# Will this change to a Trainium2 kernel pass its check?

The kernel runs 3 model parts in a row (swinl, vae, smol135) on the 8 cores of one Trainium2 chip. It is written with Tile and Bass and kept as a source tree under src/, which a build step joins into one file. The check builds it, runs it in the instruction-level simulator with the race detector on, and compares the outputs with a reference. The source before the change passes.

## The change

~~~diff
--- a/src/common/consts.py
+++ b/src/common/consts.py
@@ -46,13 +46,14 @@
 def clear(k):
     k.dve.memset(k.t["vecrows1"], 0.0).then_inc(k.sem("consts.clear"), 1)
 def turn(k, part, bank):
-    rows, first = ROWS[part], part * ROWS[0]
+    rows = ROWS[part]
     k.pe.wait_ge(k.sem("consts"), 2)
     k.pe.wait_ge(*landed(k, (L_EARLY, L_LATE)[part]))
-    out = k.bank16[bank][:, :rows]
-    k.pe.transpose(out, k.t[f"vecrows{part}"][:rows, :], k.t["ident"][:rows, :rows]).then_inc(k.sem("vecs"), 1)
+    k.pe.transpose(k.bank16[bank][:, :rows], k.t[f"vecrows{part}"][:rows, :], k.t["ident"][:rows, :rows]).then_inc(k.sem("vecs"), 1)
+def keep(k, part, bank):
+    rows, first = ROWS[part], part * ROWS[0]
     k.dve.wait_ge(k.sem("vecs"), 2 * part + 1)
-    k.dve.tensor_copy(k.t["vecs"][:, first : first + rows], out).then_inc(k.sem("vecs"), 1)
+    k.dve.tensor_copy(k.t["vecs"][:, first : first + rows], k.bank16[bank][:, :rows]).then_inc(k.sem("vecs"), 1)
 def residual_tiles(k):
     k.dve.wait_ge(k.sem("consts"), 2)
     for tile, n in ((k.t["swinl.addA"], 96), (k.t["swinl.addB"], 64)):
--- a/src/schedule.py
+++ b/src/schedule.py
@@ -27,8 +27,8 @@
 def swinl(k):
     consts.make(k)
     consts.turn(k, 0, 7)
+    qkv.prepare(k)
     ln1.run(k)
-    qkv.prepare(k)
     hand.prepare(k)
     prep.constants(k)
     consts.residual_tiles(k)
@@ -37,6 +37,7 @@
     mixx.send(k, "attn.mixed")
     hand.pads(k)
     consts.turn(k, 1, 5)
+    consts.keep(k, 1, 5)
     wo.run(k)
     ln2.statistics(k)
     query.turn_weights(k)
--- a/src/smol135/plan.py
+++ b/src/smol135/plan.py
@@ -15,7 +15,7 @@
         ("smol.w_dn", [2, 576], BF, "conv2", "sffn"),
     ),
     *stack(
-        191424,
+        191808,
         ("smol.mixrows", [576], BF, "start", "sgather"),
         ("smol.parts", [576], F32, "start", "end"),
     ),
--- a/src/swinl/attn.py
+++ b/src/swinl/attn.py
@@ -24,20 +24,22 @@
         k.pe.wait_ge(k.sem("qkv.dve"), (4, 5, 6)[g])
         k.pe.wait_ge(k.sem("qkv.act"), (2, 4, 6)[g])
     pe.warm(k, k.bank[c.B_S[i % RING_S]][:, c.WIN :])
-    first = 288 - 32 * b
-    k.pe.matmul(out, t["flip"], t["swinl.bias"][:, g, first : first + c.WIN], start=True, stop=False)
-    k.pe.matmul(out, t["swinl.qbd"][:, g, b], t["swinl.kT"][:, g], start=False, stop=True).then_inc(k.sem("attn.scores"), 1)
+    bias, first = t["swinl.bias"][:, g], 288 - 32 * b
+    if i % 2:
+        k.pe.matmul(out[:, :64], t["flip"], bias[:, first + 256 : first + 320], start=True, stop=False, skip_group_check=True)
+        k.pe.matmul(out[:, 64:], t["flip"], bias[:, first : first + 256], start=False, stop=False, skip_group_check=True)
+    else:
+        k.pe.matmul(out, t["flip"], bias[:, first : first + 320], start=True, stop=False, skip_group_check=True)
+    keys = t["swinl.kT"][:, g, :320] if i % 2 else t["swinl.kT"][:, g, 64:]
+    k.pe.matmul(out, t["swinl.qbd"][:, g, b], keys, start=False, stop=True, skip_group_check=True).then_inc(k.sem("attn.scores"), 1)
 def turn(k, q):
-    bank, p = k.bank16[c.B_PT[q % RING_T]], k.t["swinl.p"]
+    bank, p = k.bank16[c.B_PT[q % RING_T]], k.t["swinl.p"].rearrange("p (q two) r -> p q (two r)", two=2)
     if q >= RING_T:
         k.pe.wait_ge(k.sem("attn.copy_act" if (q - RING_T) % 5 in ON_ACT else "attn.copy_dve"), copies(q - RING_T, (q - RING_T) % 5 in ON_ACT))
-    for odd in (0, 1):
-        i = 2 * q + odd
-        k.pe.wait_ge(k.sem("attn.scaled"), i + 1)
-        tile = p[:, i % RING_P]
-        for chunk in (0, 1):
-            k.pe.transpose(bank[:, 256 * chunk + 128 * odd : 256 * chunk + 128 * (odd + 1)], tile[:, 128 * chunk : 128 * (chunk + 1)], k.t["ident"])
-        last = k.pe.transpose(bank[64 * odd : 64 * odd + 64, 512:640], tile[:, 256:320], k.t["ident"])
+    k.pe.wait_ge(k.sem("attn.scaled"), 2 * q + 2)
+    for piece in range(5):
+        cols = slice(128 * piece, 128 * (piece + 1))
+        last = k.pe.transpose(bank[:, cols], p[:, q % (RING_P // 2), cols], k.t["ident"])
     last.then_inc(k.sem("attn.turned"), 1)
 def mix(k, g):
     v, pT, bank = k.t["swinl.v"], k.t["swinl.pT"][:, g % 2], k.bank[c.B_MIX[g % 2]]
@@ -56,13 +58,13 @@
             out = bank[32 * j : 32 * j + 32, : c.WIN]
             if step in (0, 2):
                 chunk = step // 2
-                rhs = pT[:, :, 256 * chunk : 256 * (chunk + 1)].rearrange("p q (o h u) -> p q o h u", o=2, h=4)[:, :, :, j]
+                rhs = pT.rearrange("p q (x u) -> p q x u", u=32)[:, :, 4 * chunk + j : 4 * chunk + j + 13 : 12]
                 lhsT = v[:, chunk, head]
                 out = out.rearrange("p (q o u) -> p q o u", q=5, o=2)
             else:
                 odd = step // 2
                 rows = slice(64 * odd, 64 * odd + 64)
-                rhs = pT[rows, :, 512 + 32 * j : 544 + 32 * j]
+                rhs = pT[rows, :, 256 + 32 * j : 288 + 32 * j]
                 lhsT = v[rows, 2, head]
                 out = out.rearrange("p (q o u) -> p q o u", q=5, o=2)[:, :, odd]
             last = k.pe.matmul(out, lhsT, rhs, start=step == 0, stop=step == 3)
@@ -80,6 +82,8 @@
             scores(k, s)
         if s >= LAG and (s - LAG) % 2 and (s - LAG) // 2 < PAIRS:
             q = (s - LAG) // 2
+            if s > c.TILES:
+                pe.warm(k, k.bank[c.B_S[0]], 2)
             turn(k, q)
             if q % 5 == 0 and q:
                 mix(k, q // 5 - 1)
--- a/src/swinl/ln1.py
+++ b/src/swinl/ln1.py
@@ -1,4 +1,4 @@
-from src.common import norms
+from src.common import consts, norms, pe
 from src.common.consts import vec
 from src.common.dt import ACT, ALU
 from src.common.stream import landed
@@ -24,12 +24,14 @@
         k.pool.wait_ge(stats, 3 * (i + 1))
         norms.rstd(k, rs[:n, i, 0:1], mv[:n, i, 1:2], t["mhalf"][:n, 0:1], c.EPS, power, 2 * (i + 1))
     for i, n in enumerate(c.ROWS):
+        pe.warm(k, k.bank[c.B_Q], 4 if i == 0 else 2)
         k.pe.wait_ge(normed, i + 1)
         for kt in range(c.KT):
             out = k.bank16[kt][:, 128 * i : 128 * i + n]
             last = k.pe.transpose(out, xn[:n, i, 128 * kt : 128 * (kt + 1)], t["ident"][:n, :n])
             if i == 2:
                 last.then_inc(turned, 1)
+    consts.keep(k, 0, c.B_K)
     k.dve.wait_ge(k.sem("vecs"), 2)
     for kt in range(c.KT):
         src, gain, bias = k.bank16[kt][:, : c.WIN], vec(k, "swinl_g_a", kt), vec(k, "swinl_b_a", kt)
--- a/src/swinl/plan.py
+++ b/src/swinl/plan.py
@@ -16,7 +16,7 @@
         ("swinl.xn", [3, 768], BF, "ln1", "qkv"),
         ("swinl.hT", [6, 320], BF, "ln1", "attn"),
         ("swinl.qbd", [3, 10, 128], BF, "start", "attn"),
-        ("swinl.kT", [3, 320], BF, "qkv", "attn"),
+        ("swinl.kT", [3, 384], BF, "qkv", "attn"),
         ("swinl.v", [3, 384], BF, "qkv", "attn"),
         ("swinl.bias", [3, 608], BF, "start", "attn"),
         ("swinl.p", [6, 320], BF, "attn", "attn"),
@@ -31,7 +31,7 @@
         ("swinl.y0", [2, 768], BF, "down", "end"),
     ),
     *stack(
-        166592,
+        166976,
         ("swinl.mixT", [3, 320], BF, "attn", "wo"),
         ("swinl.mixall", [6, 160], BF, "start", "wo"),
         ("swinl.xr", [2, 768], BF, "start", "wo"),
--- a/src/swinl/qkv.py
+++ b/src/swinl/qkv.py
@@ -39,15 +39,16 @@
     last.then_inc(k.sem("qkv.act" if engine is k.act else "qkv.dve"), 1)
 def k_evacuate(k, g, at):
     k.act.wait_ge(k.sem("qkv.pe"), at)
-    out, src = k.t["swinl.kT"][:, g], k.bank[c.B_K][:, : c.WIN]
-    k.act.activation(out, src, ACT.Identity, bias=vec(k, "swinl_b_k", g)).then_inc(k.sem("qkv.act"), 1)
+    kT, src = k.t["swinl.kT"][:, g], k.bank[c.B_K][:, : c.WIN]
+    k.act.activation(kT[:, 64:], src, ACT.Identity, bias=vec(k, "swinl_b_k", g))
+    k.act.activation(kT[:, :64], src[:, 256:], ACT.Identity, bias=vec(k, "swinl_b_k", g)).then_inc(k.sem("qkv.act"), 1)
 def v_evacuate(k):
     k.dve.wait_ge(*landed(k, c.L_BV))
     for i in range(3):
         k.dve.wait_ge(k.sem("qkv.pe"), 3 + i)
         k.dve.tensor_tensor(k.t["swinl.v"][:, i], k.bank[c.B_V[i]][:, : c.HALF], k.t["swinl.bv"], ALU.add).then_inc(k.sem("qkv.dve"), 1)
 def prepare(k):
-    k.pool.memset(k.t["swinl.qbd"], 0.0).then_inc(k.sem("qkv.clear"), 1)
+    k.dve.memset(k.t["swinl.qbd"], 0.0).then_inc(k.sem("qkv.clear"), 1)
 def first(k):
     pe_ = k.pe
     for kt in range(c.KT):
--- a/src/vae/plan.py
+++ b/src/vae/plan.py
@@ -11,7 +11,7 @@
         ("vae.w_kT", [4, 512], BF, "start", "query"),
     ),
     *stack(
-        173504,
+        173888,
         ("vae.x2T", [8, 384], BF, "start", "vattn"),
         ("vae.x2rows", [8, 512], BF, "start", "vattn"),
         ("vae.all1", [8, 32], F32, "start", "gn1"),
~~~

## Review

The diff rewrites scores, turn and mix in src/swinl/attn.py: odd tiles take a rotated key order, each pair of tiles is transposed in five pieces, and kT grows to 384 columns. In lines 1-80 of that file, which waits, rings and column orders do the scores, the transposes and the mix use?

~~~text
$ cat -n src/swinl/attn.py | sed -n '1,80p'
1	from src.common import pe
2	from src.common.dt import ACT, ALU, AX
3	from src.common.stream import landed
4	from src.swinl import config as c
5	from src.swinl import qkv
6	LAG = 4
7	RING_S, RING_P, RING_T = 3, 6, 3
8	PAIRS = c.TILES // 2
9	ON_ACT = (1, 3)
10	LATER = {2: ("q", 1), 4: ("k", 1), 6: ("q", 2), 8: ("k", 2)}
11	def copies(q, on_act):
12	    mine = [p for p in range(5) if (p in ON_ACT) == on_act]
13	    return len(mine) * (q // 5) + sum(p <= q % 5 for p in mine)
14	def run(k):
15	    pe_program(k)
16	    dve_program(k)
17	    act_program(k)
18	def scores(k, i):
19	    g, b = divmod(i, c.BLOCKS)
20	    t, out = k.t, k.bank[c.B_S[i % RING_S]][:, : c.WIN]
21	    if i >= RING_S:
22	        k.pe.wait_ge(k.sem("attn.exp"), i - RING_S + 1)
23	    if b == 0:
24	        k.pe.wait_ge(k.sem("qkv.dve"), (4, 5, 6)[g])
25	        k.pe.wait_ge(k.sem("qkv.act"), (2, 4, 6)[g])
26	    pe.warm(k, k.bank[c.B_S[i % RING_S]][:, c.WIN :])
27	    first = 288 - 32 * b
28	    k.pe.matmul(out, t["flip"], t["swinl.bias"][:, g, first : first + c.WIN], start=True, stop=False)
29	    k.pe.matmul(out, t["swinl.qbd"][:, g, b], t["swinl.kT"][:, g], start=False, stop=True).then_inc(k.sem("attn.scores"), 1)
30	def turn(k, q):
31	    bank, p = k.bank16[c.B_PT[q % RING_T]], k.t["swinl.p"]
32	    if q >= RING_T:
33	        k.pe.wait_ge(k.sem("attn.copy_act" if (q - RING_T) % 5 in ON_ACT else "attn.copy_dve"), copies(q - RING_T, (q - RING_T) % 5 in ON_ACT))
34	    for odd in (0, 1):
35	        i = 2 * q + odd
36	        k.pe.wait_ge(k.sem("attn.scaled"), i + 1)
37	        tile = p[:, i % RING_P]
38	        for chunk in (0, 1):
39	            k.pe.transpose(bank[:, 256 * chunk + 128 * odd : 256 * chunk + 128 * (odd + 1)], tile[:, 128 * chunk : 128 * (chunk + 1)], k.t["ident"])
40	        last = k.pe.transpose(bank[64 * odd : 64 * odd + 64, 512:640], tile[:, 256:320], k.t["ident"])
41	    last.then_inc(k.sem("attn.turned"), 1)
42	def mix(k, g):
43	    v, pT, bank = k.t["swinl.v"], k.t["swinl.pT"][:, g % 2], k.bank[c.B_MIX[g % 2]]
44	    k.pe.wait_ge(k.sem("attn.copy_act"), copies(5 * g + 4, True))
45	    k.pe.wait_ge(k.sem("attn.copy_dve"), copies(5 * g + 4, False))
46	    if g == 0:
47	        k.pe.wait_ge(k.sem("qkv.act"), 6)
48	        k.pe.wait_ge(k.sem("qkv.dve"), 6)
49	    if g == 2:
50	        k.pe.wait_ge(k.sem("attn.mixed"), 1)
51	    for step in range(4):
52	        if step == 3:
53	            k.pe.wait_ge(k.sem("attn.half"), g + 1)
54	        for j in range(4):
55	            head = slice(128 * g + 32 * j, 128 * g + 32 * j + 32)
56	            out = bank[32 * j : 32 * j + 32, : c.WIN]
57	            if step in (0, 2):
58	                chunk = step // 2
59	                rhs = pT[:, :, 256 * chunk : 256 * (chunk + 1)].rearrange("p q (o h u) -> p q o h u", o=2, h=4)[:, :, :, j]
60	                lhsT = v[:, chunk, head]
61	                out = out.rearrange("p (q o u) -> p q o u", q=5, o=2)
62	            else:
63	                odd = step // 2
64	                rows = slice(64 * odd, 64 * odd + 64)
65	                rhs = pT[rows, :, 512 + 32 * j : 544 + 32 * j]
66	                lhsT = v[rows, 2, head]
67	                out = out.rearrange("p (q o u) -> p q o u", q=5, o=2)[:, :, odd]
68	            last = k.pe.matmul(out, lhsT, rhs, start=step == 0, stop=step == 3)
69	        if step == 1:
70	            last.then_inc(k.sem("attn.half"), 1)
71	    last.then_inc(k.sem("attn.mix"), 1)
72	def pe_program(k):
73	    k.pe.wait_ge(k.sem("consts"), 3)
74	    k.pe.wait_ge(*landed(k, c.L_BIAS))
75	    for s in range(c.TILES + LAG + 2):
76	        if s in LATER:
77	            kind, g = LATER[s]
78	            (qkv.q_matmuls if kind == "q" else qkv.k_matmuls)(k, g)
79	        if s < c.TILES:
80	            scores(k, s)
~~~

Lines 1-80 show copy waits and the old pT order, but not the exponential. Hazards: added warm writes against exp reads of B_S[0]; partial start=True in scores; keep split from turn with vecs counts and banks; qbd memset moved to dve; larger kT; ring p. Continuing from line 80: who reads B_S and signals attn.exp, what does each engine wait for, and what runs after turn?

~~~text
$ cat -n src/swinl/attn.py | sed -n '80,140p'
80	            scores(k, s)
81	        if s >= LAG and (s - LAG) % 2 and (s - LAG) // 2 < PAIRS:
82	            q = (s - LAG) // 2
83	            turn(k, q)
84	            if q % 5 == 0 and q:
85	                mix(k, q // 5 - 1)
86	    mix(k, 2)
87	def dve_program(k):
88	    nmx, total, rin = k.t["swinl.nmx"], k.t["swinl.sum"], k.t["swinl.rin"]
89	    for s in range(c.TILES + LAG + 4):
90	        if s < c.TILES:
91	            k.dve.wait_ge(k.sem("attn.scores"), s + 1)
92	            k.dve.tensor_reduce(nmx[:, s : s + 1], k.bank[c.B_S[s % RING_S]][:, : c.WIN], AX.X, ALU.max, negate=True).then_inc(k.sem("attn.max"), 1)
93	        if s in LATER and LATER[s][0] == "q":
94	            qkv.q_evacuate(k, LATER[s][1], k.dve, 4 + 2 * LATER[s][1])
95	        if s % 2 == 0 and 2 <= s <= c.TILES:
96	            q = s // 2 - 1
97	            k.dve.wait_ge(k.sem("attn.exp"), 2 * q + 2)
98	            k.dve.reciprocal(rin[:, 2 * q : 2 * q + 2], total[:, 2 * q : 2 * q + 2]).then_inc(k.sem("attn.rin"), 1)
99	        if s % 2 and 3 <= s <= c.TILES + 1:
100	            q = (s - 3) // 2
101	            k.dve.wait_ge(k.sem("attn.rin"), q + 1)
102	            for i in (2 * q, 2 * q + 1):
103	                tile = k.t["swinl.p"][:, i % RING_P]
104	                k.dve.tensor_scalar(tile, tile, rin[:, i : i + 1], None, ALU.mult).then_inc(k.sem("attn.scaled"), 1)
105	        q = (s - LAG - 2) // 2
106	        if s % 2 == 0 and 0 <= q < PAIRS and q % 5 not in ON_ACT:
107	            copy(k, q, k.dve)
108	def copy(k, q, engine):
109	    engine.wait_ge(k.sem("attn.turned"), q + 1)
110	    if q >= 10:
111	        engine.wait_ge(k.sem("attn.mix"), 1)
112	    out, in_ = k.t["swinl.pT"][:, q // 5 % 2, q % 5], k.bank16[c.B_PT[q % RING_T]][:, :640]
113	    if engine is k.act:
114	        k.act.copy(out, in_).then_inc(k.sem("attn.copy_act"), 1)
115	    else:
116	        k.dve.tensor_copy(out, in_).then_inc(k.sem("attn.copy_dve"), 1)
117	def act_program(k):
118	    p, nmx, total = k.t["swinl.p"], k.t["swinl.nmx"], k.t["swinl.sum"]
119	    for s in range(c.TILES + LAG + 4):
120	        if s < c.TILES:
121	            k.act.wait_ge(k.sem("attn.max"), s + 1)
122	            if s >= RING_P:
123	                k.act.wait_ge(k.sem("attn.turned"), (s - RING_P) // 2 + 1)
124	            k.act.activation(
125	                p[:, s % RING_P], k.bank[c.B_S[s % RING_S]][:, : c.WIN], ACT.Exp, bias=nmx[:, s : s + 1], accum_out=total[:, s : s + 1],
126	            ).then_inc(k.sem("attn.exp"), 1)
127	        if s in LATER:
128	            kind, g = LATER[s]
129	            if kind == "q":
130	                qkv.q_evacuate(k, g, k.act, 4 + 2 * g)
131	            else:
132	                qkv.k_evacuate(k, g, 5 + 2 * g)
133	        q = (s - LAG - 2) // 2
134	        if s % 2 == 0 and 0 <= q < PAIRS and q % 5 in ON_ACT:
135	            copy(k, q, k.act)
136	        if s % 2 == 0 and q in (6, 11):
137	            mix_copy(k, q // 5 - 1)
138	    mix_copy(k, 2)
139	def mix_copy(k, g):
140	    k.act.wait_ge(k.sem("attn.mix"), g + 1)
~~~

Lines 92 and 124-126 show dve's maximum and act's exponential reading B_S, and attn.exp rising after act's read; line 36 has turn wait on attn.scaled. The diff adds pe.warm on k.bank[c.B_S[0]] ahead of turn, and on c.B_Q in ln1. Following the import of src.common.pe on line 1: which columns does warm write, with which start flag, and does it wait for anything?

~~~text
$ cat -n src/common/pe.py | sed -n '1,40p'
1	def group(k, out, pairs, start=True, stop=True):
2	    last = None
3	    for i, (lhsT, rhs) in enumerate(pairs):
4	        last = k.pe.matmul(out, lhsT, rhs, start=start and i == 0, stop=stop and i == len(pairs) - 1)
5	    return last
6	def warm(k, out, times=1):
7	    n = out.shape[1]
8	    for _ in range(times):
9	        k.pe.matmul(out, k.t["ident"], k.t["warm"][:, :n], start=True, stop=True, skip_group_check=True)
~~~

Lines 92 and 124-126 of src/swinl/attn.py show that dve and act read B_S, so bank numbers now decide several hazards: the added warm on B_S[0] and B_Q, and turn and keep of consts on banks 7, 5 and B_K. Which values have TILES, WIN, B_S, B_Q, B_K, B_V, B_PT and B_MIX in the swinl configuration that line 4 imports?

~~~text
$ grep -rnE '^(TILES|WIN|BLOCKS|HALF|KT|ROWS|B_[A-Z]+|L_[A-Z]+)\b.*=|^B_|bank16|k\.bank\[' src/swinl
src/swinl/down.py:7:    return k.bank[c.B_DOWN[part][half]][: c.PART[part], : hi - lo]
src/swinl/config.py:1:WIN, DIM, HID = 320, 768, 3072
src/swinl/config.py:2:KT = DIM // 128
src/swinl/config.py:3:HALF = DIM // 2
src/swinl/config.py:5:TILES = GROUPS * BLOCKS
src/swinl/config.py:10:ROWS = (128, 128, 64)
src/swinl/config.py:12:L_X = ((0, 16), (1, 16), (2, 16))
src/swinl/config.py:13:L_Q, L_K, L_V, L_BIAS, L_XR, L_O = (3, 16), (4, 16), (5, 16), (6, 48), (7, 64), (8, 16)
src/swinl/config.py:14:L_UP, L_DOWN = ((9, 16), (10, 16), (11, 16)), ((12, 16), (13, 16))
src/swinl/config.py:15:L_BV, L_ROWS = (15, 16), (15, 48)
src/swinl/config.py:16:B_Q, B_K, B_V = 6, 7, (0, 1, 2)
src/swinl/config.py:17:B_S, B_PT, B_MIX = (0, 1, 2), (3, 4, 5), (6, 7)
src/swinl/config.py:18:B_WO = ((0, 1), (2, 3))
src/swinl/config.py:19:B_LN2 = ((4, 5), (6, 7))
src/swinl/config.py:20:B_UP = (0, 1, 2, 3)
src/swinl/config.py:21:B_DOWN = ((4, 5), (6, 7))
src/swinl/ln2.py:11:            bank = k.bank[c.B_WO[part][half]][:n, : hi - lo]
src/swinl/ln2.py:31:            bank = k.bank16[c.B_LN2[part][kt % 2]][:, 128 * (kt // 2) : 128 * (kt // 2) + n]
src/swinl/ln2.py:37:            src = k.bank16[c.B_LN2[part][kt % 2]][:, 128 * (kt // 2) : 128 * (kt // 2) + n]
src/swinl/attn.py:20:    t, out = k.t, k.bank[c.B_S[i % RING_S]][:, : c.WIN]
src/swinl/attn.py:26:    pe.warm(k, k.bank[c.B_S[i % RING_S]][:, c.WIN :])
src/swinl/attn.py:31:    bank, p = k.bank16[c.B_PT[q % RING_T]], k.t["swinl.p"]
src/swinl/attn.py:43:    v, pT, bank = k.t["swinl.v"], k.t["swinl.pT"][:, g % 2], k.bank[c.B_MIX[g % 2]]
src/swinl/attn.py:92:            k.dve.tensor_reduce(nmx[:, s : s + 1], k.bank[c.B_S[s % RING_S]][:, : c.WIN], AX.X, ALU.max, negate=True).then_inc(k.sem("attn.max"), 1)
src/swinl/attn.py:112:    out, in_ = k.t["swinl.pT"][:, q // 5 % 2, q % 5], k.bank16[c.B_PT[q % RING_T]][:, :640]
src/swinl/attn.py:125:                p[:, s % RING_P], k.bank[c.B_S[s % RING_S]][:, : c.WIN], ACT.Exp, bias=nmx[:, s : s + 1], accum_out=total[:, s : s + 1],
src/swinl/attn.py:141:    k.act.copy(k.t["swinl.mixT"][:, g], k.bank[c.B_MIX[g % 2]][:, : c.WIN]).then_inc(k.sem("attn.mixed"), 1)
src/swinl/up.py:18:        out = k.bank[banks[m % len(banks)]][:, :n]
src/swinl/up.py:22:        src = k.bank[banks[m % len(banks)]][:, :n]
src/swinl/wo.py:10:        return k.bank[c.B_WO[part][half]][: c.PART[part], : hi - lo]
src/swinl/qkv.py:10:    out = k.bank[c.B_Q][:, : c.WIN]
src/swinl/qkv.py:16:    out = k.bank[c.B_K][:, : c.WIN]
src/swinl/qkv.py:25:            out = k.bank[c.B_V[i]][n * half : n * (half + 1), : c.HALF]
src/swinl/qkv.py:30:    src, dst = k.bank[c.B_Q], k.t["swinl.qbd"]
src/swinl/qkv.py:42:    out, src = k.t["swinl.kT"][:, g], k.bank[c.B_K][:, : c.WIN]
src/swinl/qkv.py:48:        k.dve.tensor_tensor(k.t["swinl.v"][:, i], k.bank[c.B_V[i]][:, : c.HALF], k.t["swinl.bv"], ALU.add).then_inc(k.sem("qkv.dve"), 1)
src/swinl/ln1.py:29:            out = k.bank16[kt][:, 128 * i : 128 * i + n]
src/swinl/ln1.py:35:        src, gain, bias = k.bank16[kt][:, : c.WIN], vec(k, "swinl_g_a", kt), vec(k, "swinl_b_a", kt)
~~~

pe.py lines 6-9 show warm writes every given column with start=True and no wait; config gives B_S 0-2, B_Q 6 and B_K 7, and no TILES value appears beyond GROUPS * BLOCKS. The whole-bank warm on B_S[0] thus covers columns line 125 reads. Following the consts hunk: which consts count covers ident, flip and warm, and which order of vecs holds for turn and keep?

~~~text
$ cat -n src/common/consts.py | sed -n '1,70p'
1	from src.common.dt import ALU, BF
2	from src.common.stream import landed, ring
3	EARLY = [("swinl_g_a", 6), ("swinl_b_a", 6), ("swinl_b_q", 3), ("swinl_b_k", 3)]
4	LATE = [
5	    ("swinl_g_m", 6), ("swinl_b_m", 6), ("swinl_b_up", 24), ("vae_g_r1", 4), ("vae_b_r1", 4), ("vae_b_c1c", 4), ("vae_time", 4),
6	    ("vae_g_r2", 4), ("vae_b_r2", 4), ("vae_b_c2c", 4), ("vae_g_at", 4), ("vae_b_at", 4), ("vae_b_q", 4), ("vae_b_v", 4),
7	    ("smol135_g_a", 5), ("smol135_g_m", 5), ("smol135_cos", 1), ("smol135_sin", 1),
8	]
9	L_EARLY = (14, 16 * len(EARLY))
10	L_LATE = (14, L_EARLY[1] + 16 * (len(LATE) + 2))
11	ROWS = [sum(n for _, n in part) for part in (EARLY, LATE)]
12	COLUMN, at_ = {}, 0
13	for name_, n_ in EARLY + LATE:
14	    COLUMN[name_], at_ = at_, at_ + n_
15	def vec(k, name, i=0, n=1):
16	    return k.t["vecs"][:, COLUMN[name] + i : COLUMN[name] + i + n]
17	def loads(k, part):
18	    tag, rows, out, row = (L_EARLY, L_LATE)[part], k.t[f"vecrows{part}"], [], 0
19	    wait = [(ring(k, L_EARLY[0]), L_EARLY[1])] if part else []
20	    for name, n in (EARLY, LATE)[part]:
21	        src = k.ins[name]
22	        flat = src[:, :].rearrange("o c -> (o c)") if len(src.shape) == 2 else src[:]
23	        size = flat.shape[0]
24	        if size == 32:
25	            out.append((tag, rows[row : row + 1, :].rearrange("o (q c) -> o q c", q=4), flat.rearrange("(o q c) -> o q c", o=1, q=1).to_broadcast([1, 4, 32])))
26	        else:
27	            full = size // 128
28	            out.append((tag, rows[row : row + full, :], flat[: 128 * full].rearrange("(r c) -> r c", c=128), *wait))
29	            if full < n:
30	                out.append((tag, rows[row + full : row + n, : size - 128 * full], flat[128 * full :].rearrange("(r c) -> r c", r=1)))
31	        row, wait = row + n, []
32	    return out
33	def make(k):
34	    t, pool, done = k.t, k.pool, k.sem("consts")
35	    steps = k.sem("consts.steps")
36	    pool.memset(t["ident"], 0.0).then_inc(steps, 1)
37	    pool.memset(t["flip"], 0.0).then_inc(steps, 1)
38	    pool.memset(t["ones"], 1.0)
39	    pool.memset(t["warm"], 0.0)
40	    pool.memset(t["mhalf"], -0.5).then_inc(done, 1)
41	    pool.wait_ge(steps, 1)
42	    pool.affine_select(t["ident"], t["ident"], [[-1, 128]], ALU.not_equal, 1.0, base=0, channel_multiplier=1).then_inc(done, 1)
43	    pool.wait_ge(steps, 2)
44	    flip = t["flip"].rearrange("p (j u) -> p j u", j=4)
45	    pool.affine_select(flip, flip, [[-32, 4], [1, 32]], ALU.not_equal, 1.0, base=-31, channel_multiplier=1).then_inc(done, 1)
46	def clear(k):
47	    k.dve.memset(k.t["vecrows1"], 0.0).then_inc(k.sem("consts.clear"), 1)
48	def turn(k, part, bank):
49	    rows, first = ROWS[part], part * ROWS[0]
50	    k.pe.wait_ge(k.sem("consts"), 2)
51	    k.pe.wait_ge(*landed(k, (L_EARLY, L_LATE)[part]))
52	    out = k.bank16[bank][:, :rows]
53	    k.pe.transpose(out, k.t[f"vecrows{part}"][:rows, :], k.t["ident"][:rows, :rows]).then_inc(k.sem("vecs"), 1)
54	    k.dve.wait_ge(k.sem("vecs"), 2 * part + 1)
55	    k.dve.tensor_copy(k.t["vecs"][:, first : first + rows], out).then_inc(k.sem("vecs"), 1)
56	def residual_tiles(k):
57	    k.dve.wait_ge(k.sem("consts"), 2)
58	    for tile, n in ((k.t["swinl.addA"], 96), (k.t["swinl.addB"], 64)):
59	        k.dve.tensor_copy(tile[:n], k.t["ident"][:n, :n])
60	        k.dve.memset(tile[n : n + 1], 1.0).then_inc(k.sem("consts.add"), 1)
~~~

consts.py lines 36-42 put the pool memset of warm ahead of both counts, and turn waits for consts 2 at line 50, so ident and warm precede ln1's warm; keep retains vecs 1 and 2, then 3 and 4. Following the qkv hunk: who waits for qkv.clear before writing qbd, how does k_evacuate write kT, and what writes B_K and B_Q?

~~~text
$ cat -n src/swinl/qkv.py | sed -n '1,80p'
1	from src.common import pe
2	from src.common.consts import vec
3	from src.common.dt import ACT, ALU
4	from src.common.stream import landed
5	from src.swinl import config as c
6	def q_matmuls(k, g):
7	    if g:
8	        k.pe.wait_ge(k.sem("qkv.dve"), (0, 1, 5)[g])
9	        k.pe.wait_ge(k.sem("qkv.act"), (0, 1, 3)[g])
10	    out = k.bank[c.B_Q][:, : c.WIN]
11	    w, hT = k.t["swinl.w_q"], k.t["swinl.hT"]
12	    pe.group(k, out, [(w[:, kt, 128 * g : 128 * (g + 1)], hT[:, kt]) for kt in range(c.KT)]).then_inc(k.sem("qkv.pe"), 1)
13	def k_matmuls(k, g):
14	    if g:
15	        k.pe.wait_ge(k.sem("qkv.act"), 2 * g)
16	    out = k.bank[c.B_K][:, : c.WIN]
17	    w, hT = k.t["swinl.w_k"], k.t["swinl.hT"]
18	    pe.group(k, out, [(w[:, kt, 128 * g : 128 * (g + 1)], hT[:, kt]) for kt in range(c.KT)]).then_inc(k.sem("qkv.pe"), 1)
19	def v_matmuls(k):
20	    w, hT = k.t["swinl.w_v"], k.t["swinl.hT"]
21	    k.pe.wait_ge(*landed(k, c.L_V))
22	    for i, n in enumerate(c.ROWS):
23	        rows = slice(128 * i, 128 * i + n)
24	        for half in range(128 // n):
25	            out = k.bank[c.B_V[i]][n * half : n * (half + 1), : c.HALF]
26	            last = pe.group(k, out, [(hT[:, kt, rows], w[:, kt]) for kt in range(c.KT)])
27	        last.then_inc(k.sem("qkv.pe"), 1)
28	def q_evacuate(k, g, engine, at):
29	    engine.wait_ge(k.sem("qkv.pe"), at)
30	    src, dst = k.bank[c.B_Q], k.t["swinl.qbd"]
31	    for j in ((0, 1) if engine is k.act else (2, 3)):
32	        rows = slice(32 * j, 32 * j + 32)
33	        out = dst[rows, g, :, rows]
34	        in_ = src[rows, : c.WIN].rearrange("p (b t) -> p b t", t=32)
35	        if engine is k.act:
36	            last = k.act.activation(out, in_, ACT.Identity, bias=k.t["swinl.bqs"][rows, g : g + 1], scale=c.SCALE)
37	        else:
38	            last = k.dve.tensor_scalar(out, in_, vec(k, "swinl_b_q", g)[rows], c.SCALE, ALU.add, ALU.mult)
39	    last.then_inc(k.sem("qkv.act" if engine is k.act else "qkv.dve"), 1)
40	def k_evacuate(k, g, at):
41	    k.act.wait_ge(k.sem("qkv.pe"), at)
42	    out, src = k.t["swinl.kT"][:, g], k.bank[c.B_K][:, : c.WIN]
43	    k.act.activation(out, src, ACT.Identity, bias=vec(k, "swinl_b_k", g)).then_inc(k.sem("qkv.act"), 1)
44	def v_evacuate(k):
45	    k.dve.wait_ge(*landed(k, c.L_BV))
46	    for i in range(3):
47	        k.dve.wait_ge(k.sem("qkv.pe"), 3 + i)
48	        k.dve.tensor_tensor(k.t["swinl.v"][:, i], k.bank[c.B_V[i]][:, : c.HALF], k.t["swinl.bv"], ALU.add).then_inc(k.sem("qkv.dve"), 1)
49	def prepare(k):
50	    k.pool.memset(k.t["swinl.qbd"], 0.0).then_inc(k.sem("qkv.clear"), 1)
51	def first(k):
52	    pe_ = k.pe
53	    for kt in range(c.KT):
54	        pe_.wait_ge(k.sem("ln1.dve" if kt % 2 else "ln1.act"), kt // 2 + 1)
55	    pe_.wait_ge(*landed(k, c.L_Q))
56	    q_matmuls(k, 0)
57	    pe_.wait_ge(*landed(k, c.L_K))
58	    k_matmuls(k, 0)
59	    v_matmuls(k)
60	    k.dve.tensor_scalar(k.t["swinl.bqs"], vec(k, "swinl_b_q", 0, 3), c.SCALE, None, ALU.mult).then_inc(k.sem("qkv.bqs"), 1)
61	    k.dve.wait_ge(k.sem("qkv.clear"), 1)
62	    k.act.wait_ge(k.sem("qkv.clear"), 1)
63	    k.act.wait_ge(k.sem("qkv.bqs"), 1)
64	    q_evacuate(k, 0, k.act, 1)
65	    k_evacuate(k, 0, 2)
66	    q_evacuate(k, 0, k.dve, 1)
67	    v_evacuate(k)
~~~

qkv.py lines 61-62 make dve and act wait for qkv.clear, which the moved memset on dve still raises, and the second kT activation carries qkv.act; the matmuls at lines 12 and 18 write B_Q and B_K after ln1's counts. The diff's odd scores open with start=True over 64 columns, then start=False beside them. What do the docs say of start and of accumulation groups in a bank?

~~~text
$ grep -rnE 'start=|skip_group_check|accumulat.*(bank|zero region|flag)|has_written|pending' docs
(library or docs, not printed)
~~~

docs/trainium-docs/memories/02-psum.md, found by that grep, says start=True clears written-bits for the whole bank in the quadrants used, so a following start=False overwrites unwritten columns; the odd scores therefore sum properly. Following the plan hunks, kT gains 64 BF columns per group and stacks move to 166976, 173888 and 191808. Which offsets and lifetimes do the swinl stacks have?

~~~text
$ cat -n src/swinl/plan.py | sed -n '1,60p'
1	from src.common.dt import BF, F32
2	from src.common.layout import stack
3	TENSORS = [
4	    *stack(
5	        0,
6	        ("swinl.w_up", [6, 3072], BF, "start", "up"),
7	        ("swinl.w_down", [24, 768], BF, "start", "gn2"),
8	        ("swinl.w_q", [6, 384], BF, "start", "attn"),
9	        ("swinl.w_k", [6, 384], BF, "start", "attn"),
10	        ("swinl.w_v", [6, 384], BF, "start", "qkv"),
11	        ("swinl.w_o", [6, 768], BF, "start", "wo"),
12	    ),
13	    *stack(
14	        121344,
15	        ("swinl.xw", [3, 768], BF, "start", "ln1"),
16	        ("swinl.xn", [3, 768], BF, "ln1", "qkv"),
17	        ("swinl.hT", [6, 320], BF, "ln1", "attn"),
18	        ("swinl.qbd", [3, 10, 128], BF, "start", "attn"),
19	        ("swinl.kT", [3, 320], BF, "qkv", "attn"),
20	        ("swinl.v", [3, 384], BF, "qkv", "attn"),
21	        ("swinl.bias", [3, 608], BF, "start", "attn"),
22	        ("swinl.p", [6, 320], BF, "attn", "attn"),
23	        ("swinl.pT", [2, 5, 640], BF, "attn", "attn"),
24	    ),
25	    *stack(
26	        121344,
27	        ("swinl.x1", [2, 768], F32, "wo", "gn2"),
28	        ("swinl.xn2", [2, 768], BF, "ln2", "up"),
29	        ("swinl.h2T", [6, 160], BF, "ln2", "up"),
30	        ("swinl.hidT", [24, 160], BF, "up", "gn2"),
31	        ("swinl.y0", [2, 768], BF, "down", "end"),
32	    ),
33	    *stack(
34	        166592,
35	        ("swinl.mixT", [3, 320], BF, "attn", "wo"),
36	        ("swinl.mixall", [6, 160], BF, "start", "wo"),
37	        ("swinl.xr", [2, 768], BF, "start", "wo"),
38	    ),
39	    *stack(
40	        195392,
41	        ("swinl.bv", [384], BF, "start", "qkv"),
42	        ("swinl.row_down", [768], BF, "start", "gn2"),
43	        ("swinl.st", [3, 2, 6], F32, "ln1", "ln1"),
44	        ("swinl.mv", [3, 2], F32, "ln1", "ln1"),
45	        ("swinl.rs", [3, 2], F32, "ln1", "ln1"),
46	        ("swinl.nmx", [30], F32, "attn", "attn"),
47	        ("swinl.sum", [30], F32, "attn", "attn"),
48	        ("swinl.rin", [30], F32, "attn", "attn"),
49	        ("swinl.st2", [2, 2, 6], F32, "ln2", "ln2"),
50	        ("swinl.mv2", [2, 2], F32, "ln2", "ln2"),
51	        ("swinl.rs2", [2, 2], F32, "ln2", "ln2"),
52	        ("swinl.bqs", [3], F32, "start", "attn"),
53	        ("ident", [128], BF, "start", "end"),
54	        ("flip", [128], BF, "start", "attn"),
55	        ("swinl.addA", [96], BF, "start", "wo"),
56	        ("swinl.addB", [64], BF, "start", "wo"),
57	        ("ones", [128], BF, "start", "end"),
58	        ("vecrows0", [128], BF, "start", "start"),
59	        ("vecrows1", [128], BF, "start", "wo"),
60	        ("vecs", [128], F32, "start", "end"),
~~~

Lines 15-23, with kT at the diff's 384 columns, sum, at two bytes per BF, to 121344 + 4608 + 4608 + 3840 + 7680 + 2304 + 2304 + 3648 + 3840 + 12800 = 166976, and 166976 + 1920 + 1920 + 3072 = 173888, matching the diff's starts. Following those numbers: which stacks lie at 173888, 191808 or elsewhere unmoved, and what values have config's GROUPS and BLOCKS?

~~~text
$ grep -rnE '^        [0-9]{5,6},$|^GROUPS|"(vae|smol)\.[A-Za-z0-9_]+", \[.*"(start|ln1|qkv|attn|wo|ln2|sgather|conv2|query)", "' src
src/swinl/config.py:4:GROUPS, BLOCKS = 3, 10
src/swinl/plan.py:14:        121344,
src/swinl/plan.py:26:        121344,
src/swinl/plan.py:34:        166592,
src/swinl/plan.py:40:        195392,
src/swinl/plan.py:63:        ("vae.row_o", [512], BF, "start", "vout"),
src/swinl/plan.py:64:        ("vae.group", [128], F32, "start", "gather"),
src/swinl/plan.py:65:        ("vae.identf", [128], F32, "start", "vout"),
src/vae/plan.py:5:    *stack(87552, ("vae.w_v", [4, 512], BF, "ln2", "vout"), ("vae.w_o", [4, 512], BF, "ln2", "vout")),
src/vae/plan.py:7:        96768,
src/vae/plan.py:8:        ("vae.w_c1", [12, 512], BF, "start", "conv1"),
src/vae/plan.py:9:        ("vae.w_q", [4, 512], BF, "start", "query"),
src/vae/plan.py:10:        ("vae.w_k", [4, 512], BF, "start", "ln2"),
src/vae/plan.py:11:        ("vae.w_kT", [4, 512], BF, "start", "query"),
src/vae/plan.py:14:        173504,
src/vae/plan.py:15:        ("vae.x2T", [8, 384], BF, "start", "vattn"),
src/vae/plan.py:16:        ("vae.x2rows", [8, 512], BF, "start", "vattn"),
src/vae/plan.py:17:        ("vae.all1", [8, 32], F32, "start", "gn1"),
src/vae/plan.py:18:        ("vae.all2", [8, 24], F32, "start", "gn2"),
src/vae/plan.py:19:        ("vae.all3", [8, 56], F32, "start", "query"),
src/vae/plan.py:22:        143232,
src/vae/plan.py:24:        ("vae.s1", [4, 100], BF, "wo", "conv1"),
src/vae/plan.py:25:        ("vae.s2", [4, 98], BF, "wo", "conv2"),
src/vae/plan.py:28:        ("vae.mine3", [56], F32, "conv2", "vout"),
src/vae/plan.py:29:        ("vae.x2q", [4, 112], F32, "conv2", "vout"),
src/vae/plan.py:30:        ("vae.x2b", [4, 96], BF, "conv2", "vout"),
src/vae/plan.py:32:        ("vae.hq", [4, 112], BF, "query", "query"),
src/vae/plan.py:33:        ("vae.qT", [4, 112], BF, "query", "query"),
src/vae/plan.py:34:        ("vae.qkT", [4, 112], BF, "query", "vattn"),
src/smol135/plan.py:10:        36864,
src/smol135/plan.py:11:        ("smol.w_qk", [5, 768], BF, "conv2", "sqkv"),
src/smol135/plan.py:12:        ("smol.w_v", [5, 192], BF, "conv2", "sqkv"),
src/smol135/plan.py:13:        ("smol.w_o", [5, 576], BF, "conv2", "sgather"),
src/smol135/plan.py:14:        ("smol.w_gu", [5, 384], BF, "conv2", "sffn"),
src/smol135/plan.py:15:        ("smol.w_dn", [2, 576], BF, "conv2", "sffn"),
src/smol135/plan.py:18:        191424,
src/smol135/plan.py:19:        ("smol.mixrows", [576], BF, "start", "sgather"),
src/smol135/plan.py:20:        ("smol.parts", [576], F32, "start", "end"),
src/smol135/plan.py:23:        121344,
src/smol135/plan.py:43:        ("smol.mixT", [5, 16], BF, "sgather", "sgather"),
(53 lines in all)
~~~

173888 + 6144 + 8192 + 1024 + 768 + 1792 = 191808, and 191808 + 1152 + 2304 = 195264, below 195392; TILES = 3 * 10 = 30, so the new branch first warms at s=31. Thirteen lines of that list stayed hidden. Following the ln1 hunk: which dve and act waits surround keep on bank 7 and vecs, and does warm on bank 6 meet a reader here?

~~~text
$ cat -n src/swinl/ln1.py | sed -n '1,50p'
1	from src.common import norms
2	from src.common.consts import vec
3	from src.common.dt import ACT, ALU
4	from src.common.stream import landed
5	from src.swinl import config as c
6	def run(k):
7	    t = k.t
8	    xw, xn, hT, st, mv, rs = (t[f"swinl.{n}"] for n in ("xw", "xn", "hT", "st", "mv", "rs"))
9	    stats, power, normed = k.sem("ln1.stats"), k.sem("ln1.power"), k.sem("ln1.normed")
10	    turned, on_act, on_dve = k.sem("ln1.turned"), k.sem("ln1.act"), k.sem("ln1.dve")
11	    def dve_normalize(i):
12	        n = c.ROWS[i]
13	        k.dve.wait_ge(power, 2 * (i + 1))
14	        norms.normalize(k, xn[:n, i], xw[:n, i], mv[:n, i, 0:1], rs[:n, i, 0:1]).then_inc(normed, 1)
15	    for i, n in enumerate(c.ROWS):
16	        k.dve.wait_ge(*landed(k, c.L_X[i]))
17	        norms.row_stats(k, st[:n, i], mv[:n, i], [xw[:n, i, 0:384], xw[:n, i, 384:768]], stats)
18	        k.dve.wait_ge(stats, 3 * i + 2)
19	        k.dve.bn_aggr(mv[:n, i], st[:n, i]).then_inc(stats, 1)
20	        if i:
21	            dve_normalize(i - 1)
22	    dve_normalize(2)
23	    for i, n in enumerate(c.ROWS):
24	        k.pool.wait_ge(stats, 3 * (i + 1))
25	        norms.rstd(k, rs[:n, i, 0:1], mv[:n, i, 1:2], t["mhalf"][:n, 0:1], c.EPS, power, 2 * (i + 1))
26	    for i, n in enumerate(c.ROWS):
27	        k.pe.wait_ge(normed, i + 1)
28	        for kt in range(c.KT):
29	            out = k.bank16[kt][:, 128 * i : 128 * i + n]
30	            last = k.pe.transpose(out, xn[:n, i, 128 * kt : 128 * (kt + 1)], t["ident"][:n, :n])
31	            if i == 2:
32	                last.then_inc(turned, 1)
33	    k.dve.wait_ge(k.sem("vecs"), 2)
34	    for kt in range(c.KT):
35	        src, gain, bias = k.bank16[kt][:, : c.WIN], vec(k, "swinl_g_a", kt), vec(k, "swinl_b_a", kt)
36	        if kt % 2 == 0:
37	            k.act.wait_ge(k.sem("vecs"), 2)
38	            k.act.wait_ge(turned, kt + 1)
39	            k.act.activation(hT[:, kt], src, ACT.Identity, bias=bias, scale=gain).then_inc(on_act, 1)
40	        else:
41	            k.dve.wait_ge(turned, kt + 1)
42	            k.dve.tensor_scalar(hT[:, kt], src, gain, bias, ALU.mult, ALU.add).then_inc(on_dve, 1)
~~~

ln1.py shows dve's hT writes follow keep in dve order, and qkv.py line 54 makes PE await them before B_K is rewritten; warm on bank 6 meets no reader in those lines. Still open are B_S[0] at s=31, and other users. Following attn.exp and turn, which lines over src raise or await attn.exp, vecs or qkv.clear, and call turn, warm, kT, p or pT?

~~~text
$ grep -rnE '"attn\.(exp|scaled|max)"|consts\.turn\(|pe\.warm\(|"vecs"\)|"qkv\.clear"|swinl\.(kT|p|pT)"' src
src/swinl/attn.py:22:        k.pe.wait_ge(k.sem("attn.exp"), i - RING_S + 1)
src/swinl/attn.py:26:    pe.warm(k, k.bank[c.B_S[i % RING_S]][:, c.WIN :])
src/swinl/attn.py:29:    k.pe.matmul(out, t["swinl.qbd"][:, g, b], t["swinl.kT"][:, g], start=False, stop=True).then_inc(k.sem("attn.scores"), 1)
src/swinl/attn.py:31:    bank, p = k.bank16[c.B_PT[q % RING_T]], k.t["swinl.p"]
src/swinl/attn.py:36:        k.pe.wait_ge(k.sem("attn.scaled"), i + 1)
src/swinl/attn.py:43:    v, pT, bank = k.t["swinl.v"], k.t["swinl.pT"][:, g % 2], k.bank[c.B_MIX[g % 2]]
src/swinl/attn.py:92:            k.dve.tensor_reduce(nmx[:, s : s + 1], k.bank[c.B_S[s % RING_S]][:, : c.WIN], AX.X, ALU.max, negate=True).then_inc(k.sem("attn.max"), 1)
src/swinl/attn.py:97:            k.dve.wait_ge(k.sem("attn.exp"), 2 * q + 2)
src/swinl/attn.py:103:                tile = k.t["swinl.p"][:, i % RING_P]
src/swinl/attn.py:104:                k.dve.tensor_scalar(tile, tile, rin[:, i : i + 1], None, ALU.mult).then_inc(k.sem("attn.scaled"), 1)
src/swinl/attn.py:112:    out, in_ = k.t["swinl.pT"][:, q // 5 % 2, q % 5], k.bank16[c.B_PT[q % RING_T]][:, :640]
src/swinl/attn.py:118:    p, nmx, total = k.t["swinl.p"], k.t["swinl.nmx"], k.t["swinl.sum"]
src/swinl/attn.py:121:            k.act.wait_ge(k.sem("attn.max"), s + 1)
src/swinl/attn.py:126:            ).then_inc(k.sem("attn.exp"), 1)
src/swinl/plan.py:19:        ("swinl.kT", [3, 320], BF, "qkv", "attn"),
src/swinl/plan.py:22:        ("swinl.p", [6, 320], BF, "attn", "attn"),
src/swinl/plan.py:23:        ("swinl.pT", [2, 5, 640], BF, "attn", "attn"),
src/swinl/wo.py:18:    k.pe.wait_ge(k.sem("attn.exp"), c.TILES)
src/swinl/qkv.py:42:    out, src = k.t["swinl.kT"][:, g], k.bank[c.B_K][:, : c.WIN]
src/swinl/qkv.py:50:    k.pool.memset(k.t["swinl.qbd"], 0.0).then_inc(k.sem("qkv.clear"), 1)
src/swinl/qkv.py:61:    k.dve.wait_ge(k.sem("qkv.clear"), 1)
src/swinl/qkv.py:62:    k.act.wait_ge(k.sem("qkv.clear"), 1)
src/swinl/ln1.py:33:    k.dve.wait_ge(k.sem("vecs"), 2)
src/swinl/ln1.py:37:            k.act.wait_ge(k.sem("vecs"), 2)
src/vae/query.py:10:    k.pe.wait_ge(k.sem("vecs"), 4)
src/schedule.py:29:    consts.turn(k, 0, 7)
src/schedule.py:39:    consts.turn(k, 1, 5)
src/common/consts.py:53:    k.pe.transpose(out, k.t[f"vecrows{part}"][:rows, :], k.t["ident"][:rows, :rows]).then_inc(k.sem("vecs"), 1)
src/common/consts.py:54:    k.dve.wait_ge(k.sem("vecs"), 2 * part + 1)
src/common/consts.py:55:    k.dve.tensor_copy(k.t["vecs"][:, first : first + rows], out).then_inc(k.sem("vecs"), 1)
~~~

That list shows PE awaiting attn.exp at attn.py line 22, with i - 2, and at wo.py line 18 alone, so for s=29 it reached 27; scaled 26 rests on exp 26 at line 97. Tile 27, whose exponential raises exp to 28, is uncovered at s=31. From this pair: by what rule, ordering or overlap in time, does the race detector report two accesses?

~~~text
$ grep -rnE '[Rr]ace.?[Dd]etect|[Hh]appens.before|vector.clock|data race' lib/concourse
(library or docs, not printed)
~~~

The grep's hits did not show the reporting rule, so ordering by clocks is only likely. The unordered pair on B_S[0] at s=31 weighs most. Open are the hidden plan lines and schedule.py's body. What does the check report for the changed kernel?

## Verdict

1. The change rotates odd keys, transposes each pair of tiles in five pieces, enlarges kT, splits keep from turn, moves the qbd memset to dve and adds warm matmuls.
2. Memory: the attention stack ends at 166976, mixT's at 173888, vae's at 191808 and smol's at 195264, below 195392. Thirteen hidden lines of the plan grep leave other neighbours open, with low weight.
3. Odd scores: start=True clears the bank's written-bits, so the start=False columns overwrite, then accumulate (02-psum.md). The packed pieces and mix slices agree.
4. keep precedes dve's hT writes, which qkv.py 54 awaits before B_K is rewritten. qkv.clear is awaited at 61-62. ln1's warm follows consts 2 and uses bank 6, unread there.
5. Weightiest: warm at s=31 (TILES = 30) writes all of B_S[0], ahead of turn(13). Tile 27 (27 % 3 = 0) is the bank's last; act's exponential reads columns 0-319 (attn.py 124-126) and raises attn.exp to 28.
6. Before, score writes waited at line 22, and warm touched columns from WIN on. Now PE's last attn.exp wait is 29 - 3 + 1 = 27; turn(12) awaits scaled 26, which rests on exp 26 (line 97); its copy wait is for pair 9. dve's maximum is ordered through scaled 26, act's read is not. Scaled 28 comes after warm.
7. Outcome: write and read unordered, a data race.

Forecast: data race.

## The check

~~~text
tile_stack_swinl_vae_smol135.py: 42 modules, 1881 lines
E   concourse.bass_interp.WorkerRaceCondition: Worker process crashed during simulation: 1 (exit code 1), 2 (exit code 1), 3 (exit code 1), 4 (exit code 1), 5 (exit code 1), 6 (exit code 1), 7 (exit code 1), 8 (exit code 1)
E   Worker 1 raised bass_rust.PsumBankConflict: PSUM bank conflict (core 0): PE WRITE(bank0) and the earlier Activation READ(bank0) both use PSUM bank 0, partitions 0-31, and nothing orders them: the earlier instruction is Activation instruction #53 and engine PE is only synchronized with Activation instructions through #52. Two engines may not access one 2048-byte PSUM bank within the same 32-partition quadrant at the same time, reads included and whether or not their bytes overlap (here partitions 0-127 on Activation and 0-127 on PE): the bank is one single-ported RAM per partition and the hardware does not arbitrate. On trn2 the NEFF runs to completion and NRT reports TRAINIUM_NC_ERROR_TYPE_PSUM_COLLISION (NRT_EXEC_COMPLETED_WITH_ERR, code 1004), a colliding read can return corrupted data and a colliding Activation or DVE write is mostly dropped; measured for every pairing of a PE write, an Activation read or write and a DVE read or write in one block, clean across quadrants and across banks. Order the two with a semaphore wait, or put them on different banks. (neuron-cc's schedul
E   Prior Instruction I-4743 : ACT Activation wait:S[attn_turned]>=11 out=[dt.bfloat16@timed_kernel/swinl_p_107_set+960:[[1920, 128], [1, 320]], dt.float32@timed_kernel/swinl_sum_123_set+27:[[30, 128], [1, 1]]] in=[dt.float32@bank0_set:[[512, 128], [1, 320]], dt.float32@timed_kernel/swinl_nmx_122_set+27:[[30, 128], [1, 1]], 1, 0] func=ActivationFunctionType.Exp  update:S[attn_exp]++1 layer=timed_kernel
E   Current Instruction I-4444 :  PE Matmult out=[dt.float32@bank0_set:[[512, 128], [1, 512]]] in=[dt.bfloat16@timed_kernel/warm_138_set:[[512, 128], [1, 512]], dt.bfloat16@timed_kernel/ident_129_set:[[128, 128], [1, 128]]] start_tensor_calc=True stop_tensor_calc=True tile_size=(128, 128) tile_position=(0, 0)  layer=timed_kernel
E   Prior READ AP: PhysicalAccessPattern(ap=[[512, 128], [1, 320]], offset=0, dtype=dt.float32, dynamic_ap_info=None, memref='bank0', memsetref='bank0_set', shape_register=None, bass_ap=None)
E   Current WRITE AP: PhysicalAccessPattern(ap=[[512, 128], [1, 512]], offset=0, dtype=dt.float32, dynamic_ap_info=None, memref='bank0', memsetref='bank0_set', shape_register=None, bass_ap=None)
E   Prior Instruction Traceback:
E     File "test_sim_stack_swinl_vae_smol135.py", line 1161, in test_tile_stack_swinl_vae_smol135
E       _rtest()
E     File "test_sim_stack_swinl_vae_smol135.py", line 867, in test_tile_stack_swinl_vae_smol135
E       _ret = tile_stack_swinl_vae_smol135_kernel(tc, ins, outs)
E     File "src/main.py:16, in tile_stack_swinl_vae_smol135_kernel
E       schedule__run(tc, ins, outs)
E     File "src/schedule.py:117, in schedule__run
E       schedule__swinl(k)
E     File "src/schedule.py:36, in schedule__swinl
E       swinl_attn__run(k)
E     File "src/swinl/attn.py:17, in swinl_attn__run
E       swinl_attn__act_program(k)
E     File "src/swinl/attn.py:128, in swinl_attn__act_program
E       k.act.activation(
E   Current Instruction Traceback:
E     File "test_sim_stack_swinl_vae_smol135.py", line 1161, in test_tile_stack_swinl_vae_smol135
E       _rtest()
E     File "test_sim_stack_swinl_vae_smol135.py", line 867, in test_tile_stack_swinl_vae_smol135
E       _ret = tile_stack_swinl_vae_smol135_kernel(tc, ins, outs)
E     File "src/main.py:16, in tile_stack_swinl_vae_smol135_kernel
E       schedule__run(tc, ins, outs)
E     File "src/schedule.py:117, in schedule__run
E       schedule__swinl(k)
E     File "src/schedule.py:36, in schedule__swinl
E       swinl_attn__run(k)
E     File "src/swinl/attn.py:15, in swinl_attn__run
E       swinl_attn__pe_program(k)
E     File "src/swinl/attn.py:86, in swinl_attn__pe_program
E       common_pe__warm(k, k.bank[swinl_config__B_S[0]], 2)
E     File "src/common/pe.py:9, in common_pe__warm
E       k.pe.matmul(out, k.t["ident"], k.t["warm"][:, :n], start=True, stop=True, skip_group_check=True)
E   (The other workers' errors are in this exception's `raised`, and on stderr.)
1 failed
~~~

## Finding the cause

The check reported a PsumBankConflict: PE's write to bank0 at attn.py line 86 meets the exponential of tile 27, Activation instruction 53, with PE ordered only through 52. Following the traceback's line 86: what exact lines stand around the warm call, and is there a place ahead of it where a wait on attn.exp could stand?

~~~text
$ cat -n src/swinl/attn.py | sed -n '74,114p'
74	def pe_program(k):
75	    k.pe.wait_ge(k.sem("consts"), 3)
76	    k.pe.wait_ge(*landed(k, c.L_BIAS))
77	    for s in range(c.TILES + LAG + 2):
78	        if s in LATER:
79	            kind, g = LATER[s]
80	            (qkv.q_matmuls if kind == "q" else qkv.k_matmuls)(k, g)
81	        if s < c.TILES:
82	            scores(k, s)
83	        if s >= LAG and (s - LAG) % 2 and (s - LAG) // 2 < PAIRS:
84	            q = (s - LAG) // 2
85	            if s > c.TILES:
86	                pe.warm(k, k.bank[c.B_S[0]], 2)
87	            turn(k, q)
88	            if q % 5 == 0 and q:
89	                mix(k, q // 5 - 1)
90	    mix(k, 2)
91	def dve_program(k):
92	    nmx, total, rin = k.t["swinl.nmx"], k.t["swinl.sum"], k.t["swinl.rin"]
93	    for s in range(c.TILES + LAG + 4):
94	        if s < c.TILES:
95	            k.dve.wait_ge(k.sem("attn.scores"), s + 1)
96	            k.dve.tensor_reduce(nmx[:, s : s + 1], k.bank[c.B_S[s % RING_S]][:, : c.WIN], AX.X, ALU.max, negate=True).then_inc(k.sem("attn.max"), 1)
97	        if s in LATER and LATER[s][0] == "q":
98	            qkv.q_evacuate(k, LATER[s][1], k.dve, 4 + 2 * LATER[s][1])
99	        if s % 2 == 0 and 2 <= s <= c.TILES:
100	            q = s // 2 - 1
101	            k.dve.wait_ge(k.sem("attn.exp"), 2 * q + 2)
102	            k.dve.reciprocal(rin[:, 2 * q : 2 * q + 2], total[:, 2 * q : 2 * q + 2]).then_inc(k.sem("attn.rin"), 1)
103	        if s % 2 and 3 <= s <= c.TILES + 1:
104	            q = (s - 3) // 2
105	            k.dve.wait_ge(k.sem("attn.rin"), q + 1)
106	            for i in (2 * q, 2 * q + 1):
107	                tile = k.t["swinl.p"][:, i % RING_P]
108	                k.dve.tensor_scalar(tile, tile, rin[:, i : i + 1], None, ALU.mult).then_inc(k.sem("attn.scaled"), 1)
109	        q = (s - LAG - 2) // 2
110	        if s % 2 == 0 and 0 <= q < PAIRS and q % 5 not in ON_ACT:
111	            copy(k, q, k.dve)
112	def copy(k, q, engine):
113	    engine.wait_ge(k.sem("attn.turned"), q + 1)
114	    if q >= 10:
~~~

Lines 83-87 show warm directly ahead of turn, so a wait can stand at line 86 before it. dve raises scaled 27 and 28 at line 108 only after its wait for exp 28 at line 101, so turn(13) needs exp 28 in any case. Tile 27 is the last user of bank 0 among the tiles. Does one wait on attn.exp, at 28, order the warm write after that read?

The message is a PSUM bank conflict on bank 0: PE's warm matmul from attn.py line 86 writes columns 0-511 while the Activation exponential that fills swinl.sum column 27 reads columns 0-319, and PE is synchronized only through Activation instruction 52, not 53. Tile 27 uses bank B_S[27 % 3] = 0. PE's last wait on attn.exp, in scores(29), asks for 29 - 3 + 1 = 27, met by tiles 0 to 26; the 28th increment comes with tile 27's read. turn(12) waits for scaled 26, which rests on exp 26. The added branch at lines 85-86 runs at s = 31 ahead of turn(13), whose wait for scaled 28 would have covered tile 27. The branch carries no wait of its own.

~~~diff
--- a/src/swinl/attn.py
+++ b/src/swinl/attn.py
@@ -83,6 +83,7 @@
         if s >= LAG and (s - LAG) % 2 and (s - LAG) // 2 < PAIRS:
             q = (s - LAG) // 2
             if s > c.TILES:
+                k.pe.wait_ge(k.sem("attn.exp"), c.TILES - 2)
                 pe.warm(k, k.bank[c.B_S[0]], 2)
             turn(k, q)
             if q % 5 == 0 and q:
~~~

The kernel likely passes: the wait for exp 28 orders both warm matmuls after tile 27's read, dve's maximum comes before that exponential through attn.max, and turn(13) needs exp 28 anyway, so no cycle is likely. The packed order of keys likely gives the same outputs.

~~~text
tile_stack_swinl_vae_smol135.py: 42 modules, 1882 lines
Relative error of output 0 in the simulator: 4.070e-03
Relative error of output 1 in the simulator: 4.718e-03
Relative error of output 2 in the simulator: 5.830e-03
1 passed
~~~

## Why

In src/swinl/attn.py the change added two warm matmuls ahead of turn(13) at s = 31, each writing all 512 columns of bank 0, B_S[0]. Tile 27 uses that bank, and act's exponential for it raises attn.exp to 28. PE's last wait on attn.exp, in scores(29), asked for 27, and turn(12)'s wait for attn.scaled 26 rests on exp 26. The check raised PsumBankConflict, naming Activation instruction 53 against synchronization through 52. Adding only a wait for attn.exp at c.TILES - 2, which is 28, before the warm matmuls made the kernel pass. In these runs, PE's writes to a score bank that an exponential reads held where PE had first waited for at least the attn.exp count which that exponential raises, and failed where its wait stopped one short.

Read before the verdict: src/swinl/attn.py:1-80, src/swinl/attn.py:80-140, src/common/pe.py:1-40, src/common/consts.py:1-70, src/swinl/qkv.py:1-80, src/swinl/plan.py:1-60, src/swinl/ln1.py:1-50.
